# Will this change to a Trainium2 kernel pass its check?

The kernel runs 4 model parts in a row (deberta, vae, musicgen, opt350) on the 8 cores of one Trainium2 chip. It is written with Tile and Bass and kept as a source tree under src/, which a build step joins into one file. The check builds it, runs it in the instruction-level simulator with the race detector on, and compares the outputs with a reference. The source before the change passes.

## The change

~~~diff
--- a/src/musicgen/layer.py
+++ b/src/musicgen/layer.py
@@ -21,17 +21,18 @@
         else:
             nc.vector.tensor_scalar_mul(t[:], ps, scale)
         return t
+    def prepare(self):
+        nc = self.env.nc
+        self.weights.cols.turn()
+        self.mask, self.pick = self.buf("mask"), self.buf("pick")
+        causal_mask(self.env, self.mask, MASKED)
+        nc.gpsimd.memset(self.pick[:], 0.0)
+        nc.gpsimd.affine_select(out=self.pick[:], in_=self.pick[:], pattern=[[-1, NEXT]], compare_op=ALU.not_equal, fill=0.125, base=NEXT - T, channel_multiplier=1)
     def source(self):
-        env, nc = self.env, self.env.nc
-        self.weights.cols.turn()
+        env = self.env
         memt = transposed(env, self.buf("memT"), self.weights.mem, DM)
         self.ckt = self._copy("ckT", columns_product(env, self.w["ck"], memt, KM, T))
         self.cv = self._copy("cv", rows_product(env, self.w["cv"], memt, KM, T))
-        self.mask = self.buf("mask")
-        causal_mask(env, self.mask, MASKED)
-        self.pick = self.buf("pick")
-        nc.gpsimd.memset(self.pick[:], 0.0)
-        nc.gpsimd.affine_select(out=self.pick[:], in_=self.pick[:], pattern=[[-1, NEXT]], compare_op=ALU.not_equal, fill=0.125, base=NEXT - T, channel_multiplier=1)
     def take(self, odd_rows):
         mine, self.got = self.buf("mine"), self.buf("got")
         x = Spread(self.env, self.got[:], 64)
@@ -50,14 +51,16 @@
             normalize(self.env, halves[0], mean, rs, t[:, HALVES[0]])
         gained_transpose(self.env, t, T, KD // times, cols[f"g_{norm}"], cols[f"b_{norm}"], ht, times)
         return ht
-    def _add_output(self, weight, mt, x, name, warm):
+    def _add_output(self, weight, mt, x, name, meanwhile):
         env, nc = self.env, self.env.nc
         self.x.gather(self.all[:], mt[:])
         self.x.close()
         banks = [env.banks("a") for _ in HALVES]
         for ps, half in zip(banks, x):
             nc.tensor.matmul(ps[:], lhsT=env.consts.ident[:], rhs=half, start=True, stop=False)
-        env.consts.warm(env, warm)
+        env.tc.no_sync_barrier()
+        meanwhile()
+        env.tc.no_sync_barrier()
         y, stats = self.buf(name), RowStats(env, T, 2)
         for h, (ps, at) in enumerate(zip(banks, HALVES)):
             for r in range(KD):
@@ -66,7 +69,7 @@
         for ps, at in zip(banks, HALVES):
             nc.scalar.copy(out=y[:, at], in_=ps[:])
         return y, stats, [ps[:] for ps in banks]
-    def self_attention(self, warm):
+    def self_attention(self, meanwhile):
         env = self.env
         self._open()
         stats = RowStats(env, T, 1)
@@ -76,15 +79,15 @@
         kt = self._copy("kT", columns_product(env, self.w["k"], ht, KD, T), act=True)
         v = self._copy("v", rows_product(env, self.w["v"], ht, KD, T), act=True)
         mt = two_heads(env, self.buf, qt, kt, v, self.mask)
-        self.y, self.stats, self.ps = self._add_output("o", mt, (self.got[:], self.got[:]), "x1", warm)
-    def cross_attention(self, warm):
+        self.y, self.stats, self.ps = self._add_output("o", mt, (self.got[:], self.got[:]), "x1", meanwhile)
+    def cross_attention(self, meanwhile):
         env = self.env
         self._open()
         ht = self._transposed(self.stats, self.ps, "c")
         qt = self._copy("qT", columns_product(env, self.w["cq"], ht, KD, T), -SCALE)
         mt = two_heads(env, self.buf, qt, self.ckt, self.cv)
         env.nc.scalar.preload_act_table(ACT.Gelu_apprx_tanh)
-        self.y, self.stats, self.ps = self._add_output("co", mt, [self.y[:, at] for at in HALVES], "x2", warm)
+        self.y, self.stats, self.ps = self._add_output("co", mt, [self.y[:, at] for at in HALVES], "x2", meanwhile)
     def mlp(self):
         env, nc = self.env, self.env.nc
         self.parts24, part = self.buf("parts24"), self.buf("part24")
--- a/src/musicgen/plan.py
+++ b/src/musicgen/plan.py
@@ -30,8 +30,8 @@
     Buf("m_pick", (24,), BF, "m1", "m3"),
     Buf("m_part24", (KD * 24,), BF, "m3", "m3"),
     Buf("m_parts24", (8, KD * 24), BF, "m2", "o1"),
-    Buf("m_part", (D,), BF, "o1", "o2"),
-    Buf("m_parts", (8, OWN_D), BF, "o1", "o2"),
+    Buf("m_part", (D,), BF, "m3", "o2"),
+    Buf("m_parts", (8, OWN_D), BF, "m3", "o2"),
     Buf("m_own", (OWN_D,), BF, "o1", "o2"),
     Buf("m_y", (D,), BF, "o1", "o2"),
 ]
--- a/src/opt350/layer.py
+++ b/src/opt350/layer.py
@@ -56,7 +56,7 @@
         x.gather(got[:], mt[:])
         x.close()
         ps, self.x1 = self._start(self.xt, 0), self.buf("x1")
-        fill()
+        self.env.consts.warm(env, 3)
         self._norm(self._tiles("o", got, KD, KD, ps), "a", self.x1)
     def mlp(self, fill):
         env, nc = self.env, self.env.nc
--- a/src/schedule.py
+++ b/src/schedule.py
@@ -79,23 +79,30 @@
     y0_main = d.collect(d.main)
     v.attention(rest.step)
     m.take(v.odd_rows)
+    m.prepare()
     rest.drain()
     v.all_rows()
     y0_main.store()
-    m.source()
     hold(m.got[:])
     o.weights.output()
-    m.self_attention(9)
+    def first_wait():
+        m.source()
+        env.consts.warm(env, 4)
+    def second_wait():
+        o.keys()
+        env.consts.warm(env, 3)
+    m.self_attention(first_wait)
     y0_rest = d.collect(d.rest)
     hold(m.all[:])
     o.weights.mlp()
-    m.cross_attention(9)
+    m.cross_attention(second_wait)
     y0_rest.store()
     y1_all = v.collect()
     m.mlp()
-    o.keys()
+    rest.add(m.output())
+    rest.step(1)
     y1_all.store()
-    rest.add(m.output())
     o.attention(m.parts24, rest.step)
     o.mlp(rest.step)
+    rest.drain()
 
~~~

## Review

Nothing has been shown yet beyond the change itself, which moves the mask work, the source products, the keys and the output generator in the schedule. What order of phases and steps does src/schedule.py set before the change?

~~~text
$ cat -n src/schedule.py | sed -n '1,80p'
1	from concourse.bass import MemoryType
2	from src.common.arena import Arena, Banks
3	from src.common.consts import Consts, buffers
4	from src.common.stream import Stream
5	from src.common.weave import Filler
6	from src.deberta import layer as deberta
7	from src.deberta.config import MAIN0, T
8	from src.deberta.plan import BUFFERS as DEBERTA
9	from src.musicgen import layer as musicgen
10	from src.musicgen.plan import BUFFERS as MUSICGEN
11	from src.opt350 import layer as opt350
12	from src.opt350.plan import BUFFERS as OPT350
13	from src.stages import STAGES
14	from src.vae import layer as vae
15	from src.vae.config import HALO, KC, OWN
16	from src.vae.plan import BUFFERS as VAE
17	SMALL_SLOTS = 4
18	ARENA_BYTES = 188 * 1024
19	ROLES = {
20	    "t": (0, 1, 2),
21	    "o": (2, 1, 1),
22	    "sb": (3, 1, 1),
23	    "sa": (4, 2, 2),
24	    "a": (2, 1, 2),
25	    "g": (2, 1, 1),
26	    "r": (3, 1, 1),
27	    "m": (4, 1, 4),
28	    "w": (4, 1, 4),
29	}
30	def run_all(env):
31	    tc = env.tc
32	    with (
33	        tc.tile_pool(name="small", bufs=SMALL_SLOTS) as small,
34	        tc.tile_pool(name="arena", bufs=1) as arena,
35	        tc.tile_pool(name="banks", bufs=1, space=MemoryType.PSUM) as banks,
36	        tc.manual_schedule(),
37	    ):
38	        env.small_pool = small
39	        env.arena = Arena(env, arena, [*buffers(STAGES[0], STAGES[-1]), *DEBERTA, *VAE, *MUSICGEN, *OPT350], STAGES, ARENA_BYTES)
40	        env.banks = Banks(banks, ROLES)
41	        stages(env)
42	def stages(env):
43	    d, v, m, o = deberta.Layer(env), vae.Layer(env), musicgen.Layer(env), opt350.Layer(env)
44	    env.stream = Stream(env)
45	    d.load_first()
46	    env.consts = Consts(env)
47	    env.consts.warm(env, 8)
48	    hold = env.stream.hold
49	    d.project()
50	    d.attend()
51	    hold(d.mix_main[:])
52	    v.w.convs()
53	    v.w.projections()
54	    m.weights.outputs()
55	    d.main.attention_output(d.mix_main, d.own_main)
56	    v.prepare()
57	    d.main.up()
58	    rest = Filler(env.tc)
59	    rest.add(d.rest.attention_output(d.mix_rest, d.own_rest))
60	    d.main.down(rest.step)
61	    rest.drain()
62	    v.w.turn()
63	    v.share_first(d.main.t, d.cols["g_m"], d.cols["b_m"])
64	    rest.add(d.rest.mlp())
65	    d.main.result(v.xh[:, :, HALO : HALO + OWN], KC)
66	    rest.step(2)
67	    hold(v.got[:8])
68	    m.weights.source()
69	    v.first(rest.step)
70	    rest.step(2)
71	    hold(v.got[:8])
72	    m.weights.projections()
73	    v.second(rest.step)
74	    rest.add(v.w.turn_keys(), first=True)
75	    rest.step(5)
76	    hold(v.all[:])
77	    m.weights.mlp()
78	    o.weights.early()
79	    y0_main = d.collect(d.main)
80	    v.attention(rest.step)
~~~

The change moves m_part and m_parts in the plan file from phase o1 to phase m3, which alters their placement. What buffers and phases does src/musicgen/plan.py declare?

~~~text
$ cat -n src/musicgen/plan.py | sed -n '1,80p'
1	from src.common.arena import Buf
2	from src.common.env import BF, F32
3	from src.musicgen.config import D, DM, KD, KF, KM, OWN_D, OWN_FF, T
4	BUFFERS = [
5	    Buf("m_vec", (128,), BF, "v1", "m1"),
6	    Buf("m_vecT", (48,), F32, "m1", "m3"),
7	    Buf("m_mem", (DM,), BF, "v1", "m1"),
8	    Buf("m_memT", (KM, T), BF, "m1", "m1"),
9	    *(Buf(f"m_w_{n}", (KM, OWN_D), BF, "v1", "m1") for n in ("ck", "cv")),
10	    Buf("m_ckT", (T,), BF, "m1", "m2"),
11	    Buf("m_cv", (OWN_D,), BF, "m1", "m2"),
12	    *(Buf(f"m_w_{n}", (KD, OWN_D), BF, "v2", "m1") for n in "qkv"),
13	    Buf("m_w_cq", (KD, OWN_D), BF, "v2", "m2"),
14	    Buf("m_w_o", (KD, D), BF, "d_mlp", "m1"),
15	    Buf("m_w_co", (KD, D), BF, "d_mlp", "m2"),
16	    Buf("m_w_up", (KD, OWN_FF), BF, "v3", "m3"),
17	    Buf("m_w_down", (KF, D), BF, "v3", "o2"),
18	    Buf("m_mask", (T,), BF, "m1", "m1"),
19	    Buf("m_mine", (512,), BF, "v3", "m1"),
20	    Buf("m_got", (512,), BF, "v3", "m1"),
21	    Buf("m_x1", (D,), BF, "m1", "m2"),
22	    Buf("m_x2", (D,), BF, "m2", "o2"),
23	    Buf("m_t", (D,), BF, "m1", "m3"),
24	    Buf("m_hT", (KD, T), BF, "m1", "m3"),
25	    *(Buf(f"m_{n}", (T,), BF, "m1", "m2") for n in ("qT", "kT", "v", "mixT")),
26	    Buf("m_p", (2, T), F32, "m1", "m2"),
27	    *(Buf(f"m_{n}", (2, T), BF, "m1", "m2") for n in ("pb", "pT")),
28	    Buf("m_all", (8, T), BF, "m1", "m2", 2),
29	    Buf("m_hid", (KF, T), BF, "m3", "o2"),
30	    Buf("m_pick", (24,), BF, "m1", "m3"),
31	    Buf("m_part24", (KD * 24,), BF, "m3", "m3"),
32	    Buf("m_parts24", (8, KD * 24), BF, "m2", "o1"),
33	    Buf("m_part", (D,), BF, "o1", "o2"),
34	    Buf("m_parts", (8, OWN_D), BF, "o1", "o2"),
35	    Buf("m_own", (OWN_D,), BF, "o1", "o2"),
36	    Buf("m_y", (D,), BF, "o1", "o2"),
37	]
~~~

The schedule file imports Arena and Banks from src/common/arena.py. How does that file place buffers and hand out banks?

~~~text
$ cat -n src/common/arena.py | sed -n '1,80p'
1	from concourse import mybir
2	from src.common.env import F32
3	ALIGN = 32
4	class Buf:
5	    def __init__(self, name, cols, dtype, first, last, bufs=1):
6	        self.name, self.cols, self.dtype, self.bufs = name, tuple(cols), dtype, bufs
7	        self.first, self.last = first, last
8	        n = mybir.dt.size(dtype)
9	        for c in self.cols:
10	            n *= c
11	        self.slot = -(-n // ALIGN) * ALIGN
12	        self.size = self.slot * bufs
13	def place(bufs, stages, limit):
14	    at = {s: i for i, s in enumerate(stages)}
15	    span = {b.name: (at[b.first], at[b.last]) for b in bufs}
16	    assert len(span) == len(bufs), "two buffers share a name"
17	    order = sorted(bufs, key=lambda b: (-(b.size * (1 + span[b.name][1] - span[b.name][0])), -b.size, b.name))
18	    placed, offsets = [], {}
19	    for b in order:
20	        lo, hi = span[b.name]
21	        busy = sorted((o, o + n) for o, n, l, h in placed if l <= hi and lo <= h)
22	        offset = 0
23	        for a, z in busy:
24	            if a - offset >= b.size:
25	                break
26	            offset = max(offset, z)
27	        assert offset + b.size <= limit, f"no room for {b.name}: {b.size} bytes from {offset}, limit {limit}"
28	        placed.append((offset, b.size, lo, hi))
29	        offsets[b.name] = offset
30	    return offsets
31	def peaks(bufs, stages):
32	    at = {s: i for i, s in enumerate(stages)}
33	    return {s: sum(b.size for b in bufs if at[b.first] <= i <= at[b.last]) for i, s in enumerate(stages)}
34	class Arena:
35	    def __init__(self, env, pool, bufs, stages, limit):
36	        self.pool, self.env = pool, env
37	        self.bufs = {b.name: b for b in bufs}
38	        self.offsets = place(bufs, stages, limit)
39	        self.top = max(self.offsets[b.name] + b.size for b in bufs)
40	    def __call__(self, name):
41	        b = self.bufs[name]
42	        return self.pool.tile([128, *b.cols], b.dtype, name=name, offset=self.offsets[name], bufs=b.bufs)
43	class Banks:
44	    BANK = 2048
45	    def __init__(self, pool, roles):
46	        self.pool, self.roles = pool, roles
47	    def __call__(self, role, dtype=F32, cols=None):
48	        first, width, slots = self.roles[role]
49	        cols = cols or width * self.BANK // mybir.dt.size(dtype)
50	        return self.pool.tile([128, cols], dtype, name=f"ps_{role}", tag=f"ps_{role}", offset=first * self.BANK, bufs=slots)
~~~

The output generator is handed to rest.add and followed by rest.step(1), so the step count likely decides when its pieces run. How does src/common/weave.py count steps, drain and the value ANY?

~~~text
$ cat -n src/common/weave.py | sed -n '1,16p'
1	PE, ANY = "pe", "any"
2	class Filler:
3	    def __init__(self, tc):
4	        self.tc, self.queue, self.kind = tc, [], None
5	    def add(self, pieces, first=False):
6	        self.queue.insert(0 if first else len(self.queue), [pieces, next(pieces)])
7	    def step(self, n=1, kind=ANY):
8	        self.tc.no_sync_barrier()
9	        while n > 0 and self.queue and (kind == ANY or self.queue[0][1] == PE):
10	            n -= 1
11	            self.queue[0][1] = next(self.queue[0][0], None)
12	            if self.queue[0][1] is None:
13	                self.queue.pop(0)
14	        self.tc.no_sync_barrier()
15	    def drain(self):
16	        self.step(1 << 30)
~~~

The plan lists m_vecT, m_mask and m_pick from m1 while prepare now opens them before rest.drain and v.all_rows; Filler.step runs up to n pieces, one by default. Which deberta buffers of src/deberta/plan.py live through v3, so those bytes could be shared?

~~~text
$ cat -n src/deberta/plan.py | sed -n '1,46p'
1	from src.common.arena import Buf
2	from src.common.env import BF, F32
3	from src.deberta.config import D, KD, KF, OWN_MAIN, OWN_REST, RT, T
4	from src.deberta.inputs import WA, WB, WR
5	BUFFERS = [
6	    Buf("d_x", (2, D), BF, "d_in", "d_in", 6),
7	    Buf("d_xT", (KD, T), BF, "d_in", "d_att"),
8	    *(Buf(f"d_w{n}", (KD, 192), BF, "d_in", "d_in") for n in "kv"),
9	    Buf("d_wq", (KD, 192), BF, "d_in", "d_att"),
10	    Buf("d_vec1", (128,), BF, "d_in", "d_in"),
11	    Buf("d_vec1T", (2,), F32, "d_in", "d_in"),
12	    Buf("d_bv", (128,), BF, "d_in", "d_in"),
13	    Buf("d_qtmp", (512,), F32, "d_in", "d_att"),
14	    Buf("d_neg", (1,), F32, "d_in", "d_att"),
15	    Buf("d_pick", (2,), F32, "d_in", "d_att"),
16	    Buf("d_kT", (T,), BF, "d_in", "d_att"),
17	    Buf("d_qa", (T,), BF, "d_in", "d_att"),
18	    Buf("d_qb", (640,), BF, "d_in", "d_att"),
19	    Buf("d_v", (RT, 2, 65), BF, "d_in", "d_att"),
20	    *(Buf(f"d_bias_{n}", (w,), BF, "d_in", "d_att") for n, w in (("a", WA), ("b", WB), ("r", WR))),
21	    Buf("d_s", (T,), F32, "d_att", "d_att", 2),
22	    Buf("d_p", (T,), BF, "d_att", "d_att", 2),
23	    Buf("d_pT", (T,), BF, "d_att", "d_att", 2),
24	    Buf("d_low", (2,), F32, "d_att", "d_att", 2),
25	    Buf("d_inv", (4,), F32, "d_att", "d_att"),
26	    Buf("d_mixn", (4, 64), BF, "d_att", "d_att", 2),
27	    Buf("d_send", (8, OWN_MAIN), BF, "d_att", "d_att"),
28	    Buf("d_send_rest", (8, OWN_REST), BF, "d_att", "d_att"),
29	    Buf("d_mix", (8, OWN_MAIN), BF, "d_att", "d_mlp"),
30	    Buf("d_mix_rest", (8, OWN_REST), BF, "d_att", "d_mlp"),
31	    Buf("d_own", (D,), BF, "d_in", "d_mlp"),
32	    Buf("d_own_rest", (D,), BF, "d_in", "d_mlp"),
33	    Buf("d_wo", (8, D), BF, "d_in", "d_mlp"),
34	    Buf("d_up", (KD, KF * 128), BF, "d_in", "v2"),
35	    Buf("d_down", (KF, D), BF, "d_in", "v3"),
36	    Buf("d_vec2", (128,), BF, "d_in", "d_att"),
37	    Buf("d_vec2T", (60,), F32, "d_att", "v3"),
38	    Buf("d_rows", (2, D), BF, "d_in", "d_mlp"),
39	    Buf("dm_t", (D,), BF, "d_mlp", "v1"),
40	    Buf("dm_x1T", (KD, OWN_MAIN), BF, "d_mlp", "d_mlp"),
41	    Buf("dm_hid", (KF, OWN_MAIN), BF, "d_mlp", "d_mlp"),
42	    Buf("dm_y", (D,), BF, "v1", "v3"),
43	    *(Buf(f"dr_{n}", (KD, OWN_REST), t, "d_mlp", "v3") for n, t in (("z", F32), ("c", F32), ("w", BF), ("x1T", BF), ("yT", BF))),
44	    Buf("dr_hid", (KF, OWN_REST), BF, "v1", "v3"),
45	    Buf("dr_y", (D,), BF, "v2", "m1"),
46	]
~~~

The buffer sizes are written with constants such as KD, KF and OWN_D, whose values have not been shown. Which values do the config files set?

~~~text
$ grep -rnE '^[A-Z][A-Z0-9_, ]* = ' src
src/opt350/config.py:1:B, D, E, S, FF = 24, 1024, 64, 128, 4096
src/opt350/config.py:2:KD = D // 128
src/opt350/config.py:3:OWN_FF = 512
src/opt350/config.py:4:KF = OWN_FF // 128
src/opt350/config.py:5:EPS = 1e-05
src/opt350/config.py:6:SCALE = 0.125
src/opt350/plan.py:4:BH = 2 * B
src/opt350/plan.py:5:BUFFERS = [
src/opt350/attention.py:3:BH = 2 * B
src/stages.py:1:STAGES = ("d_in", "d_att", "d_mlp", "v1", "v2", "v3", "m1", "m2", "m3", "o1", "o2")
src/main.py:3:PAIRS = ("core_a", "core_b")
src/main.py:4:ALL = ("core_a", "core_b", "hbm")
src/deberta/config.py:1:T, D, E, FF = 1280, 768, 64, 3072
src/deberta/config.py:2:KD, KF, RT = D // 128, FF // 128, T // 128
src/deberta/config.py:3:EPS = 1e-05
src/deberta/config.py:4:SCALE = 0.125
src/deberta/config.py:5:MAIN0, MAIN, REST = 256, 1024, 256
src/deberta/config.py:6:OWN_MAIN, OWN_REST = 128, 32
src/deberta/config.py:7:BIAS_W = 2559
src/deberta/inputs.py:5:WA, WB, WR = 2432, 1664, 1280
src/deberta/mlp.py:4:HALVES = (slice(0, 384), slice(384, 768))
src/deberta/mlp.py:5:PER = 4
src/deberta/plan.py:5:BUFFERS = [
src/deberta/rest.py:5:N = OWN_REST
src/deberta/attention.py:5:SPLIT = 4
src/musicgen/config.py:1:T, D, DM, E, FF = 128, 1024, 768, 64, 4096
src/musicgen/config.py:2:KD, KM = D // 128, DM // 128
src/musicgen/config.py:3:OWN_D, OWN_FF = 128, 512
src/musicgen/config.py:4:KF = OWN_FF // 128
src/musicgen/config.py:5:EPS = 1e-05
src/musicgen/config.py:6:SCALE = 0.125
src/musicgen/config.py:7:MASKED = 1.0e30
src/musicgen/layer.py:9:NEXT = 24
src/musicgen/layer.py:10:HALVES = (slice(0, 512), slice(512, 1024))
src/musicgen/plan.py:4:BUFFERS = [
src/vae/config.py:1:T, C, GROUPS = 1024, 512, 32
src/vae/config.py:2:KC = C // 128
src/vae/config.py:3:OWN = 128
src/vae/config.py:4:EPS = 1e-06
src/vae/config.py:5:SCALE = 0.044194174
(66 lines in all)
~~~

v.all_rows now stands after prepare in program order, and v.odd_rows before it. Which tiles do attention, odd_rows, all_rows and collect in src/vae/layer.py read and write?

~~~text
$ cat -n src/vae/layer.py | sed -n '60,110p'
60	        env, nc, c, half = self.env, self.env.nc, self.w.cols, self.w.half
61	        a, b = self.groups.scale_shift(self.got, half["g_r2"], half["b_r2"])
62	        fill(1, PE)
63	        self.got, self.all = env.arena("v_got3"), env.arena("v_all")
64	        self.x = Exchange(env, [self.got[:8], self.all[:]], sems=3)
65	        self.x2, xb = env.arena("v_x2"), env.arena("v_x2b")
66	        silu = Silu(env, self.y, a, b, env.arena("v_h2"), OWN + 2)
67	        env.consts.warm(env, 4)
68	        silu.start(1, self.ends)
69	        nc.scalar.preload_act_table(ACT.Exp)
70	        def evacuate(o, ps):
71	            nc.vector.scalar_tensor_tensor(out=self.x2[:, o, :], in0=ps, scalar=c["b_c2c"][:, o : o + 1], in1=self.own[:, o, :], op0=ALU.add, op1=ALU.add)
72	            nc.scalar.copy(out=xb[:, o, :], in_=self.x2[:, o, :])
73	        convolve(env, self.w.taps[1], silu, OWN, evacuate)
74	        halves = [(self.all[:, i].rearrange("p r k t -> p r (k t)"), xb[:, 2 * i : 2 * i + 2, :].rearrange("p k t -> p (k t)")) for i in range(2)]
75	        self.x.gather(*halves[0], 1)
76	        self._share(self.x2, 3)
77	        self.x.gather(*halves[1], 2)
78	        self.x.close()
79	    def attention(self, fill):
80	        env, nc, c = self.env, self.env.nc, self.w.cols
81	        rows = env.arena("v_rows")
82	        turn_rows(env, self.all, rows, range(5), "a")
83	        a, b = self.groups.scale_shift(self.got, c["g_at"], c["b_at"])
84	        h = env.arena("v_h3")
85	        for k in range(KC):
86	            if k % 2:
87	                nc.scalar.activation(out=h[:, k, :], in_=self.x2[:, k, :], func=ACT.Identity, bias=b[:, k : k + 1], scale=a[:, k : k + 1])
88	            else:
89	                nc.vector.tensor_scalar(out=h[:, k, :], in0=self.x2[:, k, :], scalar1=a[:, k : k + 1], scalar2=b[:, k : k + 1], op0=ALU.mult, op1=ALU.add)
90	        q = queries(env, self.w, h, a)
91	        turn_rows(env, self.all, rows, range(5, 8), "v")
92	        p, total = weights(env, q, self.all)
93	        fill(2, PE)
94	        mt = attend(env, self.w, p, total, rows, a, b)
95	        self.y3 = env.arena("v_y3")
96	        transposed_product(env, self.w.w["o"], mt, lambda o, ps: nc.vector.scalar_tensor_tensor(out=self.y3[:, o, :], in0=ps, scalar=c["b_o"][:, o : o + 1], in1=self.x2[:, o, :], op0=ALU.add, op1=ALU.add))
97	    def odd_rows(self, out):
98	        env = self.env
99	        ps = env.banks("t", BF, C)
100	        for k in range(KC):
101	            env.nc.tensor.transpose(ps[0:64, 128 * k : 128 * (k + 1)], self.y3[:, k, 1::2], env.consts.ident[:])
102	        env.nc.vector.tensor_copy(out=out, in_=ps[0:64, :])
103	    def all_rows(self):
104	        env, self.out = self.env, self.env.arena("v_y")
105	        ps = env.banks("t", BF, C)
106	        for k in range(KC):
107	            env.nc.tensor.transpose(ps[:, 128 * k : 128 * (k + 1)], self.y3[:, k, :], env.consts.ident[:])
108	        env.nc.scalar.copy(out=self.out[:], in_=ps[:])
109	    def collect(self):
110	        return Collect(self.env, "y1_rows", self.out[:], self.env.outs[1], OWN)
~~~

The v3 pieces of rest that stay for the drain after prepare are those of d.rest.mlp. Which pieces does src/deberta/rest.py yield, of which kinds, and which tiles does the tail read?

~~~text
$ cat -n src/deberta/rest.py | sed -n '1,60p'
1	from src.common.env import ACT, ALU, BF
2	from src.common.norms import ColumnNorm
3	from src.common.weave import ANY, PE
4	from src.deberta.config import D, EPS, KD, KF, OWN_REST
5	N = OWN_REST
6	def at(j):
7	    return slice(128 * j, 128 * (j + 1))
8	class Rest:
9	    def __init__(self, env, w, cols):
10	        self.env, self.w, self.cols, self.buf = env, w, cols, lambda n: env.arena(f"dr_{n}")
11	    def _evacuate(self, ps, z, bias):
12	        b = self.cols[bias].unsqueeze(2).to_broadcast([128, KD, N])
13	        self.env.nc.vector.tensor_add(out=z[:], in0=ps[:, : KD * N].rearrange("p (k t) -> p k t", k=KD), in1=b)
14	    def _norm(self, z, which, out):
15	        norm = ColumnNorm(self.env, z, KD, N, EPS, self.buf("c"), self.buf("w"))
16	        norm.cast()
17	        yield ANY
18	        norm.center()
19	        yield ANY
20	        norm.root(self.cols[f"g_{which}"])
21	        yield ANY
22	        norm.scale(self.cols[f"b_{which}"], out[:])
23	    def _product(self, ps, j, terms):
24	        for i, (lhs, rhs) in enumerate(terms):
25	            self.env.nc.tensor.matmul(ps[:, N * j : N * (j + 1)], lhsT=lhs, rhs=rhs, start=i == 0, stop=i == len(terms) - 1)
26	    def attention_output(self, mix, x):
27	        w, ident, ps = self.w["wo"], self.env.consts.ident, self.env.banks("m")
28	        for j in range(KD):
29	            if j % 2 == 0:
30	                yield PE
31	            self._product(ps, j, [(x[:N, at(j)], ident[:N, :N]), *((w[:, r, at(j)], mix[:, r, :]) for r in range(8))])
32	        yield ANY
33	        z, self.x1 = self.buf("z"), self.buf("x1T")
34	        self._evacuate(ps, z, "b_o")
35	        yield from self._norm(z, "a", self.x1)
36	    def mlp(self):
37	        env, nc, x1, hid = self.env, self.env.nc, self.x1, self.buf("hid")
38	        for f0 in range(0, KF, 4):
39	            yield PE
40	            ps = env.banks("m")
41	            for i in range(4):
42	                for k in range(KD):
43	                    nc.tensor.matmul(ps[:, N * i : N * (i + 1)], lhsT=self.w["up"][:, k, at(f0 + i)], rhs=x1[:, k, :], start=k == 0, stop=k == KD - 1)
44	            for i in range(4):
45	                f = f0 + i
46	                nc.scalar.activation(out=hid[:, f, :], in_=ps[:, N * i : N * (i + 1)], func=ACT.Gelu_apprx_tanh, bias=self.cols["b_up"][:, f : f + 1], scale=1.0)
47	        ps = env.banks("r")
48	        for j in range(KD):
49	            yield PE
50	            self._product(ps, j, [(env.consts.ident[:], x1[:, j, :]), *((self.w["down"][:, k, at(j)], hid[:, k, :]) for k in range(KF))])
51	        yield ANY
52	        z, yt = self.buf("z"), self.buf("yT")
53	        self._evacuate(ps, z, "b_down")
54	        yield from self._norm(z, "m", yt)
55	        yield ANY
56	        ps = env.banks("t", BF, D)
57	        for k in range(KD):
58	            nc.tensor.transpose(ps[:N, at(k)], yt[:, k, :], env.consts.ident[:])
59	        self.y = self.buf("y")
60	        nc.vector.tensor_copy(out=self.y[:N, :], in_=ps[:N, :])
~~~

Placed by arena.py lines 13 to 30, m_mask (256 bytes, m1) falls after m_memT at 16384 to 17920, so at 17920 to 18176, inside d_down at 0 to 36864 (ends v3). How many rest pieces does v.first consume, and does v.second call fill elsewhere?

~~~text
$ cat -n src/vae/layer.py | sed -n '20,62p'
20	        self.x = Exchange(env, [self.got[:8], self.edges[0:4, :]], sems=2)
21	        self.ends = (env.consts.col(LEFT_OK), env.consts.col(RIGHT_OK))
22	    def _share(self, x, n, slot=0):
23	        out = self.env.arena(f"v_out{n}")
24	        self.groups.moments(x, out)
25	        self.x.gather(self.got[:8], out[:8, :], slot)
26	    def share_first(self, t, gain, bias):
27	        env = self.env
28	        self.gain, self.bias = gain, bias
29	        self.xh = env.arena("v_xh")
30	        self.own = self.xh[:, 0:KC, HALO : HALO + OWN]
31	        self.x.neighbours(self.edges[0:4, :], t[0:2, 0:C], t[OWN - 2 : OWN, 0:C], 1)
32	        gained_transpose(env, t, OWN, KC, gain, bias, self.own)
33	        self._share(self.own, 1)
34	        self.x.close()
35	    def _halo(self):
36	        env, nc = self.env, self.env.nc
37	        ps = env.banks("t", BF, 4 * KC)
38	        for k in range(KC):
39	            nc.tensor.transpose(ps[:, 4 * k : 4 * (k + 1)], self.edges[0:4, 128 * k : 128 * (k + 1)], env.consts.ident[:4, :4])
40	        m = env.small((KC, 4), F32, "halo")
41	        spread = lambda v, n: v[:, 0:KC].unsqueeze(2).to_broadcast([128, KC, n])
42	        nc.vector.tensor_mul(out=m[:], in0=ps[:].rearrange("p (k c) -> p k c", c=4), in1=spread(self.gain, 4))
43	        for src, at in ((0, 0), (2, OWN + HALO)):
44	            nc.vector.tensor_add(out=self.xh[:, 0:KC, at : at + 2], in0=m[:, :, src : src + 2], in1=spread(self.bias, 2))
45	    def first(self, fill):
46	        env, nc, half = self.env, self.env.nc, self.w.half
47	        self._halo()
48	        a, b = self.groups.scale_shift(self.got, half["g_r1"], half["b_r1"])
49	        fill(1, PE)
50	        self.got = env.arena("v_got2")
51	        self.x = Exchange(env, [self.got[:8]])
52	        self.y = env.arena("v_y1")
53	        silu = Silu(env, self.xh[:, 0:KC], a, b, env.arena("v_h1"), OWN + 4)
54	        env.consts.warm(env, 4)
55	        silu.start(2, self.ends)
56	        convolve(env, self.w.taps[0], silu, OWN + 2, lambda o, ps: nc.scalar.activation(out=self.y[:, o, :], in_=ps, func=ACT.Identity, bias=self.w.first[:, o : o + 1], scale=1.0))
57	        self._share(self.y[:, :, 1 : 1 + OWN], 2)
58	        self.x.close()
59	    def second(self, fill):
60	        env, nc, c, half = self.env, self.env.nc, self.w.cols, self.w.half
61	        a, b = self.groups.scale_shift(self.got, half["g_r2"], half["b_r2"])
62	        fill(1, PE)
~~~

rest.mlp in src/deberta/rest.py has six up pieces, six down pieces that read w["down"], then five others; the question is whether down pieces remain at prepare. How many pieces does turn_keys put ahead in src/vae/weights.py?

~~~text
$ cat -n src/vae/weights.py | sed -n '1,37p'
1	from src.common.env import BF
2	from src.common.stream import Columns, rows_first
3	from src.common.weave import ANY
4	from src.vae.config import C, KC
5	VECTORS = ("g_r1", "b_r1", "b_c1c", "time", "g_r2", "b_r2", "b_c2c", "g_at", "b_at", "b_q", "b_v", "b_o")
6	class Weights:
7	    def __init__(self, env):
8	        self.env, self.ins = env, env.layer_inputs("vae_")
9	    def convs(self):
10	        env, ins = self.env, self.ins
11	        load = lambda c, j: rows_first(env, f"v_w_c{c}_{j}", ins[f"w_c{c}"][j])
12	        self.taps = [[load(1, j) for j in range(3)]]
13	        self.cols = Columns(env, "v_vec", 52)
14	        for n in VECTORS:
15	            self.cols.add(n, ins[n][0] if n == "time" else ins[n])
16	        self.cols.load()
17	        self.taps.append([load(2, j) for j in range(3)])
18	    def projections(self):
19	        env, ins = self.env, self.ins
20	        self.w = {n: rows_first(env, f"v_w_{n}", ins[f"w_{n}"]) for n in "kqvo"}
21	    def turn_keys(self):
22	        env, t = self.env, self.env.arena("v_w_kT")
23	        for e in range(KC):
24	            yield ANY
25	            ps = env.banks("t", BF, C)
26	            for k in range(KC):
27	                env.nc.tensor.transpose(ps[:, 128 * k : 128 * (k + 1)], self.w["k"][:, k, 128 * e : 128 * (e + 1)], env.consts.ident[:])
28	            env.nc.vector.tensor_copy(out=t[:, e, :], in_=ps[:])
29	        self.w["kT"] = t
30	    def turn(self):
31	        self.cols.turn()
32	        t, self.half = self.env.arena("v_half"), {}
33	        for i, n in enumerate(("g_r1", "b_r1", "g_r2", "b_r2")):
34	            self.half[n] = t[:, KC * i : KC * (i + 1)]
35	            self.env.nc.vector.tensor_scalar_mul(self.half[n], self.cols[n], 0.5)
36	        self.first = self.env.arena("v_first")
37	        self.env.nc.vector.tensor_add(out=self.first[:], in0=self.cols["b_c1c"], in1=self.cols["time"])
~~~

The rule for an arena tile opened over bytes that an older tile still uses has not been shown. What do the docs say on release and offset placement?

~~~text
$ grep -rnE 'offset=|released when|release[sd]? (at|after|when|by|on)|last (use|access|read)|new tile|older tile|dead tile|rotat' docs
(library or docs, not printed)
~~~

Before prepare the steps run 2, 1, 2, 1, 1 (four of step(5) go to turn_keys) and 2: nine of seventeen mlp pieces, so three down pieces remain. The docs grep pointed to 02-tile.md, lines 48 to 65. What does Tile do when the older overlapping tile is used again?

~~~text
$ cat -n docs/trainium-docs/programming-models/02-tile.md | sed -n '44,68p'
(library or docs, not printed)
~~~

02-tile.md line 48 says of tiles placed by offset that the first write to one is held back until the last use of those written before it on the same bytes. Does the check stop at m_mask over d_down?

## Verdict

1. The change moves causal_mask and the pick from m.source, after rest.drain, to m.prepare, before it. The plan still starts m_mask at m1.
2. arena.py lines 13 to 30 put d_down (24 * 768 * 2 = 36864 bytes, to v3) at 0. At m1, m_memT holds 16384 to 17920 and m_mask 17920 to 18176, inside d_down.
3. Of the 17 pieces of rest.mlp (deberta/rest.py lines 38 to 60), 2 + 1 + 2 + 1 + 1 + 2 = 9 have run at prepare; four of step(5) go to turn_keys. Three of the six down pieces, which read d_down at line 50, remain for rest.drain.
4. Before, the drain preceded the mask. Now the first write of m_mask must wait for the last use of d_down (02-tile.md line 48). That use stands behind the no_sync_barrier that opens step (weave.py line 8), which likely makes it follow that write in the schedule: a cycle.
5. m_vecT and m_pick fall on v_rows, whose readers in v.attention (vae/layer.py lines 81 to 94) come earlier: no cycle there.
6. The m3 start of m_part and m_parts covers rest.step(1).
7. Open, with less weight: the library's code for the barrier, which was not read.

Forecast: deadlock.

## The check

~~~text
tile_stack_deberta_vae_musicgen_opt350.py: 38 modules, 1896 lines
E   concourse.bass_interp.DeadlockException: Deadlock detected!
E   Tile m_mask_6566 (needed by I-6568, InstMemset from src/common/heads.py:5) is waiting for a slot of tag 'offset=17920 bytes=256 bufs=1 align_bytes=32' of pool 'arena' (bufs=1); live tiles on the bytes of that tag's free slots: d_down_500.
E   If tiles on the same bytes must be live at the same time, give one of them other bytes, for example with offset= or a larger ring window.
Core 0 deadlocked waiting for tile slot m_mask_6566 (space=SB, bytes=32768, tag=Some("offset=17920 bytes=256 bufs=1 align_bytes=32_arena_98")) in I-6568
(cores stuck: [0]; every core's waits and its program are in check.log)
1 failed
~~~

## Finding the cause

The check stopped at m_mask over d_down: the memset of heads.py line 5 waits for bytes 17920 to 18176, and d_down is still live there. Does the kernel pass once the three buffers that prepare opens are declared from v3 in src/musicgen/plan.py?

Tile's scheduler names m_mask at offset 17920, 256 bytes, needed by the memset of src/common/heads.py line 5, and d_down as the live tile on those bytes. The change calls m.prepare() before rest.drain() in src/schedule.py, so the mask is opened in stage v3, while src/musicgen/plan.py still declares m_mask from m1 and src/deberta/plan.py declares d_down to v3. For arena.py line 21 the spans do not meet, so both share bytes. Three down pieces of src/deberta/rest.py line 50 still read d_down in the drain, behind the barrier of weave.py line 8; the memset waits for those reads and they likely wait behind it. m_vecT and m_pick are opened by the same prepare with the same m1 declaration.

~~~diff
--- a/src/musicgen/plan.py
+++ b/src/musicgen/plan.py
@@ -3,7 +3,7 @@
 from src.musicgen.config import D, DM, KD, KF, KM, OWN_D, OWN_FF, T
 BUFFERS = [
     Buf("m_vec", (128,), BF, "v1", "m1"),
-    Buf("m_vecT", (48,), F32, "m1", "m3"),
+    Buf("m_vecT", (48,), F32, "v3", "m3"),
     Buf("m_mem", (DM,), BF, "v1", "m1"),
     Buf("m_memT", (KM, T), BF, "m1", "m1"),
     *(Buf(f"m_w_{n}", (KM, OWN_D), BF, "v1", "m1") for n in ("ck", "cv")),
@@ -15,7 +15,7 @@
     Buf("m_w_co", (KD, D), BF, "d_mlp", "m2"),
     Buf("m_w_up", (KD, OWN_FF), BF, "v3", "m3"),
     Buf("m_w_down", (KF, D), BF, "v3", "o2"),
-    Buf("m_mask", (T,), BF, "m1", "m1"),
+    Buf("m_mask", (T,), BF, "v3", "m1"),
     Buf("m_mine", (512,), BF, "v3", "m1"),
     Buf("m_got", (512,), BF, "v3", "m1"),
     Buf("m_x1", (D,), BF, "m1", "m2"),
@@ -27,7 +27,7 @@
     *(Buf(f"m_{n}", (2, T), BF, "m1", "m2") for n in ("pb", "pT")),
     Buf("m_all", (8, T), BF, "m1", "m2", 2),
     Buf("m_hid", (KF, T), BF, "m3", "o2"),
-    Buf("m_pick", (24,), BF, "m1", "m3"),
+    Buf("m_pick", (24,), BF, "v3", "m3"),
     Buf("m_part24", (KD * 24,), BF, "m3", "m3"),
     Buf("m_parts24", (8, KD * 24), BF, "m2", "o1"),
     Buf("m_part", (D,), BF, "m3", "o2"),
~~~

The build likely gets past the mask, since place then keeps m_mask, m_pick and m_vecT off d_down and the other v3 buffers, and the arena likely still has room below 188 * 1024 bytes. The check likely passes.

~~~text
tile_stack_deberta_vae_musicgen_opt350.py: 38 modules, 1896 lines
Relative error of output 0 in the simulator: 3.900e-03
Relative error of output 1 in the simulator: 4.738e-03
Relative error of output 2 in the simulator: 5.710e-03
Relative error of output 3 in the simulator: 1.147e-02
1 passed
~~~

The fix was run again with one part left out at a time (lines of the changed kernel):
- src/musicgen/plan.py:6: not needed, the check passes without it.
- src/musicgen/plan.py:18: needed; without it: E   concourse.bass_interp.DeadlockException: Deadlock detected!
- src/musicgen/plan.py:30: not needed, the check passes without it.

What is left of the fix, which passes:

~~~diff
--- a/src/musicgen/plan.py
+++ b/src/musicgen/plan.py
@@ -15,7 +15,7 @@
     Buf("m_w_co", (KD, D), BF, "d_mlp", "m2"),
     Buf("m_w_up", (KD, OWN_FF), BF, "v3", "m3"),
     Buf("m_w_down", (KF, D), BF, "v3", "o2"),
-    Buf("m_mask", (T,), BF, "m1", "m1"),
+    Buf("m_mask", (T,), BF, "v3", "m1"),
     Buf("m_mine", (512,), BF, "v3", "m1"),
     Buf("m_got", (512,), BF, "v3", "m1"),
     Buf("m_x1", (D,), BF, "m1", "m2"),
~~~

## Why

The change calls m.prepare() before rest.drain() in src/schedule.py, while src/musicgen/plan.py still starts m_mask at m1. src/common/arena.py therefore lets m_mask share bytes with d_down, which ends at v3. Three down pieces of src/deberta/rest.py, whose line 50 reads d_down, remain for the drain. Tile's scheduler stopped the build at the memset of src/common/heads.py line 5: m_mask waits at offset 17920 and d_down is live there. Declaring m_mask alone from v3 passed; m_vecT and m_pick could stay at m1. The runs do not isolate whether the barrier in Filler.step is needed for the deadlock.

In these runs, m_mask opened ahead of the drain failed on bytes shared with d_down, and held with its span starting at v3; opened after the drain, the m1 start held.

Read before the verdict: src/schedule.py:1-80, src/musicgen/plan.py:1-80, src/common/arena.py:1-80, src/common/weave.py:1-16, src/deberta/plan.py:1-46, src/vae/layer.py:60-110, src/deberta/rest.py:1-60, src/vae/layer.py:20-62, src/vae/weights.py:1-37, docs/trainium-docs/programming-models/02-tile.md:44-68.
